# Will this change to a Trainium2 kernel pass its check?

The kernel runs 3 model parts in a row (pe, gru, lumina) on the 8 cores of one Trainium2 chip. It is written with Tile and Bass and kept as a source tree under src/, which a build step joins into one file. The check builds it, runs it in the instruction-level simulator with the race detector on, and compares the outputs with a reference. The source before the change passes.

## The change

~~~diff
--- a/src/common/banks.py
+++ b/src/common/banks.py
@@ -10,7 +10,7 @@
     ("max_first", (1, 2, 3, 4), "att", "att", ("max",)),
     ("score", (3, 4, 5), "att", "att", ("max_first",)),
     ("out", (6, 7), "att", "att", ()),
-    ("mod", (5,), "att", "att", ("score",)),
+    ("mod", (5, 7), "att", "att", ("score", "out")),
     ("own", (1, 2), "att", "att", ("max", "max_first")),
     ("wo0", (0,), "att", "att", ("max",)),
     ("norm0", (1, 2), "att", "att", ("max", "max_first", "own")),
--- a/src/lumina/mod.py
+++ b/src/lumina/mod.py
@@ -1,7 +1,8 @@
 from src.common import banks, vectors
 from src.common.names import ACT, P
 from src.lumina.config import GAIN_A, GAIN_M, KC, SHIFT_A, SHIFT_M
-BANK = banks.of("mod")
+BANKS = banks.of("mod")
+THIRD = 384
 def vector(k, which, c=0, count=1):
     at = KC * which + c
     return k.sb.l_mod[:, :, :].rearrange("p r j -> p (r j)")[:, at : at + count]
@@ -14,21 +15,29 @@
     k.pool.chain(nc.gpsimd.tensor_mul(sb.l_c0[:, :], sb.l_th[:, :], cond))
     k.pool.chain(nc.gpsimd.tensor_add(sb.l_c0[:, :], sb.l_c0[:, :], cond))
     return k.pool.mark(nc.gpsimd.tensor_scalar_mul(sb.l_silu[:, :], sb.l_c0[:, :], 0.5))
-def chunk(k, j, silu):
-    nc, sb = k.nc, k.sb
+def rows(k, silu, marks):
+    nc, sb, n, part = k.nc, k.sb, THIRD, len(marks)
     k.pe.after(k.pool, silu)
+    if part >= 2:
+        k.pe.after(k.act, marks[part - 2])
     for i in range(3):
         k.stream.wait(k.pe, f"l_mod{i}")
+    ps = sb.bank(BANKS[part % 2])[:, 0:n]
     for c in range(KC):
-        inst = nc.tensor.matmul(sb.bank(BANK)[:, j : j + 1], lhsT=sb.l_w_mod[:, c, j * P : (j + 1) * P], rhs=sb.l_silu[:, c : c + 1], start=(c == 0), stop=(c == KC - 1))
-    return inst
-def columns(k, silu, blocks):
-    for j in blocks:
-        inst = chunk(k, j, silu)
+        j, lhs = c % 4, sb.l_silu[:, c : c + 1].broadcast_to([P, 32])
+        rhs = sb.l_w_mod[:, c, part * n : (part + 1) * n]
+        inst = nc.tensor.matmul(ps[32 * j : 32 * j + 32], lhsT=lhs, rhs=rhs, start=c < 4, stop=c >= KC - 4, skip_group_check=True)
+    k.act.after(k.pe, k.pe.mark(inst))
+    marks.append(k.act.mark(nc.scalar.copy(sb.l_mrow[:, part * n : (part + 1) * n], ps)))
+def columns(k, mark):
+    nc, sb = k.nc, k.sb
+    k.pe.after(k.act, mark)
+    for j in range(9):
+        inst = nc.tensor.matmul(sb.bank(BANKS[1])[:, j : j + 1], lhsT=sb.l_mrow[:, j * P : (j + 1) * P], rhs=sb.k_32th[:, :], start=True, stop=True)
     return k.pe.mark(inst)
 def keep(k, mark):
     k.dve.after(k.pe, mark)
-    return k.dve.mark(k.nc.vector.tensor_add(k.sb.l_modown[:, :], k.sb.bank(BANK)[:, 0:9], vectors.col(k, "lumina_b_mod", 0, 9)))
+    return k.dve.mark(k.nc.vector.tensor_add(k.sb.l_modown[:, :], k.sb.bank(BANKS[1])[:, 0:9], vectors.col(k, "lumina_b_mod", 0, 9)))
 def send(k, read, past):
     for line, m in (*past, (k.dve, read)):
         k.pool.after(line, m)
--- a/src/lumina/plan.py
+++ b/src/lumina/plan.py
@@ -11,6 +11,7 @@
     ("l_w_up", W0 + 59904, (P, 12, 512), BF, "gru", "l_ff"),
     ("l_w_down", W0 + 72192, (P, 4, 1536), BF, "gru", "l_down"),
     ("l_silu", 3264, (P, 12), BF, "start", "wo"),
+    ("l_mrow", A0 + 52736, (P, 1152), BF, "att", "att"),
     ("l_modown", 3296, (P, 9), F32, "start", "gru"),
     ("l_mod", 3360, (P, 8, 9), F32, "start", "end"),
     ("l_g1", 3648, (P, 12), F32, "start", "end"),
--- a/src/pe/first.py
+++ b/src/pe/first.py
@@ -1,5 +1,4 @@
 from src.common import banks, rope, vectors
-from src.common.warm import warm
 from src.lumina import mod
 from src.pe import attention, norm, project
 from src.pe.config import CHUNKS, TILES, by_block
@@ -28,18 +27,19 @@
     def turn(self, t):
         norm.turn(self.k, self.n, t, banks.of("tile"), project.BANK_SPARE, IDLE.get(t, 0))
     def bias(self):
-        project.fold_bias(self.k, self.fold, self.loads.qkv, self.loads.early)
+        for load in (self.loads.qkv, self.loads.early):
+            load.done(self.k.pe)
+        project.fold_bias(self.k, self.fold)
+    def columns(self):
+        project.fold_columns(self.k, self.fold)
     def gain(self):
-        project.fold_gain(self.k, self.fold, self.loads.early)
-    def more_gain(self):
-        project.fold_more(self.k, self.fold)
+        project.fold_gain(self.k, self.fold, self.loads.qkv, self.loads.early)
     def ready(self, i):
-        self.k.pe.after(self.k.act, self.fold.bias)
         self.k.pe.after(self.k.act, self.n.copied[min(4 * i + 3, TILES - 1)])
         for pair in self.fold.scaled:
             self.k.pe.after(*pair)
     def product(self, i, which):
-        project.product(self.k, self.p, i, CHUNKS[i], which)
+        project.product(self.k, self.p, i, CHUNKS[i], which, self.fold)
     def value_product(self, i, *tiles):
         self.marks[i] = project.value_product(self.k, self.p, i, CHUNKS[i], tiles)
     def values(self, i):
@@ -74,17 +74,16 @@
     f.stats(3)
     f.scale(2)
     f.turn(2)
+    f.scale(3)
+    f.turn(3)
+    f.gain()
+    f.bias()
     f.stats(4)
-    f.bias()
-    f.scale(3)
-    f.gain()
-    f.turn(3)
-    f.more_gain()
     f.spread(0, 0, 1, 2, 3)
+    f.columns()
     f.stats(5)
     f.scale(4)
     f.stats(6)
-    warm(k, project.BANK_SPARE, 6)
     f.ready(0)
     f.product(0, 1)
     f.turn(4)
--- a/src/pe/layer.py
+++ b/src/pe/layer.py
@@ -39,7 +39,7 @@
         k.pool.after(k.dve, projected.turns[2, 0].raw)
         k.sp.after(k.pool, k.pool.mark(nc.gpsimd.memset(sb.pe_xo[:, 1], 0.0)))
         load.own_rows(k, loads.own)
-        k.stream.each(down, 3, 2)
+        k.stream.each(down, 3, 2, [(k.pe, k.mod)])
     projected.late[2] = load_behind_projections
     def after_maxes():
         own.append(output.Own(k, loads.own, s.wide.read[s.wide.count - 1]))
@@ -47,15 +47,17 @@
         own.append(t)
         products = [lambda m=m: t.products(range(m, m + 2), free) for m in range(0, 8, 2)]
         return [*own[0].calls(), *products, lambda: t.residual(own[0].mark)]
-    def columns(*blocks):
-        k.mod = mod.columns(k, projected.silu, blocks)
-    for i in range(5):
-        projected.beside[i] = lambda i=i: columns(*range(2 * i, min(2 * i + 2, 9)))
-    projected.beside[5] = lambda: read.append(mod.keep(k, k.mod))
+    def columns():
+        k.mod = mod.columns(k, rows[-1])
+        read.append(mod.keep(k, k.mod))
+    rows = []
+    for i in range(3):
+        projected.beside[i] = lambda: mod.rows(k, projected.silu, rows)
+    projected.beside[4] = columns
     attention.run(k, projected, s, after_maxes, read)
     (own, first_tokens), read = own, read[0]
     k.x.off(k.sp, "mix2")
-    k.stream.each(down_last, 2, 8, [(k.pe, k.mod)])
+    k.stream.each(down_last, 2, 8)
     h2, parts = output.run(k, s, own.mark, first_tokens, lambda i, ready: mlp.first_part(k, i, ready), lambda mark, cols: mlp.move_residual(k, mark, cols))
     mod.send(k, read, [h2])
     act = mlp.up(k, h2, parts)
--- a/src/pe/plan.py
+++ b/src/pe/plan.py
@@ -5,16 +5,17 @@
 DN_COLS = 6 * P
 ROWS = (
     ("w_qkv", W_QKV, (P, 3, 8, P), BF, "start", "qkv"),
+    ("w_qkvg", W_DN + 27648, (P, 3, 8, P), BF, "start", "qkv"),
     ("w_o", W_O, (P, 8, 1024), BF, "start", "wo"),
     ("w_up", W_UP, (P, 8, 8, 512), BF, "start", "up"),
     ("w_dn_last", W_DN, (P, 32, 2 * P), BF, "att", "l_wo"),
     ("w_dn", W_DN + 16384, (P, 32, DN_COLS), BF, "att", "down"),
     ("pe_x", X_TILES, (P, 10, 1024), BF, "start", "qkv"),
     ("pe_hT", A0, (P, 8, 1280), BF, "start", "qkv"),
-    ("pe_hn", W_DN + 32768, (P, 4, 1024), BF, "start", "qkv"),
+    ("pe_hn", W_DN + 33792, (P, 4, 1024), BF, "start", "qkv"),
     ("pe_qb", A0 + 20736, (P, 2, 2, 512), BF, "start", "qkv"),
     ("pe_t1", A0 + 26624, (P, 2, 512), BF, "start", "qkv"),
-    ("pe_t2", W_DN + 40960, (P, 2, 512), BF, "start", "qkv"),
+    ("pe_t2", W_DN + 41984, (P, 2, 512), BF, "start", "qkv"),
     ("pe_cvb", A0 + 28672, (P, P), F32, "start", "qkv"),
     ("pe_qa", A0 + 29184, (P, 2, 1280), BF, "start", "att"),
     ("pe_ka", A0 + 34304, (P, 2, 1280), BF, "start", "att"),
@@ -24,7 +25,7 @@
     ("pe_mixall", A0 + 49664, (P, 8, 160), BF, "start", "wo"),
     ("v_bqkv", A0 + 53504, (1, 3, P), BF, "start", "qkv"),
     ("pe_angn", A0 + 52224, (P, 2, 10, 32), BF, "start", "qkv"),
-    ("pe_angx", W_DN + 43008, (P, 8, 2, 32, 2), BF, "start", "qkv"),
+    ("pe_angx", A0 + 42080, (P, 8, 2, 32, 2), BF, "start", "qkv"),
     ("pe_PT0", A0, (P, 10, 512), BF, "att", "att"),
     ("pe_PT1", A0 + 10240, (P, 10, 512), BF, "att", "att"),
     ("pe_m2", A0 + 20480, (P, 2, 4, 2), F32, "att", "att"),
--- a/src/pe/project.py
+++ b/src/pe/project.py
@@ -2,14 +2,12 @@
 from src.common.names import ACT, ALU, P
 from src.pe.config import KC
 BANK_Q, BANK_K, BANKS_TURN, BANK_V, BANK_SPARE = (banks.of(n) for n in ("q", "k", "pair", "v", "spare"))
-BY_ACT, BY_DVE = range(2), (range(2, 4), range(4, KC))
+BY_DVE, BY_POOL = range(5), range(5, KC)
 class Fold:
-    scaled, bias = [], 0
-def fold_bias(k, f, weights, early):
+    scaled, bias, cqk = [], 0, 0
+def fold_bias(k, f):
     nc, sb = k.nc, k.sb
-    weights.done(k.pe)
-    early.done(k.pe)
-    ps, pv = sb.bank(BANK_Q), sb.bank(BANK_K)[:, 0:P]
+    ps, pv = sb.bank(BANKS_TURN[0]), sb.bank(BANKS_TURN[1])[:, 0:P]
     for i in range(2):
         for c in range(KC):
             nc.tensor.matmul(ps[:, i : i + 1], lhsT=sb.w_qkv[:, i, c], rhs=sb.v_ba[:, c : c + 1], start=(c == 0), stop=False)
@@ -20,33 +18,32 @@
     f.v = k.pe.mark(nc.tensor.matmul(pv, lhsT=sb.k_ones[0:1, :], rhs=sb.v_bqkv[:, 2], start=False, stop=True))
     k.act.after(k.pe, f.v)
     f.bias = k.act.mark(nc.scalar.copy(sb.pe_cvb[:, :], pv))
-def fold_gain(k, f, early):
+def fold_columns(k, f):
+    k.dve.after(k.pe, f.qk)
+    f.cqk = k.dve.mark(k.nc.vector.tensor_copy(k.sb.v_cqk[:, :], k.sb.bank(BANKS_TURN[0])[:, 0:2]))
+def fold_gain(k, f, weights, early):
     nc, sb = k.nc, k.sb
     early.done(k.dve)
     gains = k.dve.chain(nc.vector.tensor_copy(sb.v_gaf[:, :], sb.v_ga[:, :]))
-    k.act.after(k.dve, gains)
-    for c in BY_ACT:
-        inst = nc.scalar.activation(out=sb.w_qkv[:, :, c], in_=sb.w_qkv[:, :, c], func=ACT.Copy, scale=sb.v_gaf[:, c : c + 1])
-    f.scaled = [(k.act, k.act.mark(inst))]
-    k.dve.after(k.pe, f.v)
-    nc.vector.tensor_copy(sb.v_cqk[:, :], sb.bank(BANK_Q)[:, 0:2])
-    fold_more(k, f, BY_DVE[0])
-def fold_more(k, f, chunks=BY_DVE[1]):
-    for c in chunks:
-        inst = k.nc.vector.tensor_scalar_mul(k.sb.w_qkv[:, :, c], k.sb.w_qkv[:, :, c], k.sb.v_gaf[:, c : c + 1])
-    f.scaled.append((k.dve, k.dve.mark(inst)))
+    for line, engine, chunks in ((k.dve, nc.vector, BY_DVE), (k.pool, nc.gpsimd, BY_POOL)):
+        weights.done(line)
+        line.after(k.dve, gains)
+        for c in chunks:
+            inst = engine.tensor_scalar_mul(sb.w_qkvg[:, :, c], sb.w_qkv[:, :, c], sb.v_gaf[:, c : c + 1])
+        f.scaled.append((line, line.mark(inst)))
 class Chunks:
     def __init__(self):
         self.raw, self.angled, self.turns, self.values = {}, {}, {}, {}
-def product(k, s, i, chunk, which):
+def product(k, s, i, chunk, which, f):
     nc, sb = k.nc, k.sb
     _, _, t0, n, _, _ = chunk
     ps = sb.bank((BANK_Q, BANK_K)[which])[:, 0:n]
     k.pe.after(k.act, s.raw.get((i - 1, which)))
     for c in range(KC):
-        inst = nc.tensor.matmul(ps, lhsT=sb.w_qkv[:, which, c], rhs=sb.pe_hT[:, c, t0 : t0 + n], start=(c == 0), stop=(c == KC - 1))
+        inst = nc.tensor.matmul(ps, lhsT=sb.w_qkvg[:, which, c], rhs=sb.pe_hT[:, c, t0 : t0 + n], start=(c == 0), stop=(c == KC - 1))
     k.act.after(k.pe, k.pe.mark(inst))
     k.act.after(k.dve, s.angled.get((i - 2, which)))
+    k.act.after(k.dve, f.cqk)
     s.raw[i, which] = k.act.mark(nc.scalar.activation(out=sb.pe_qb[:, i % 2, which, 0:n], in_=ps, func=ACT.Identity, bias=sb.v_cqk[:, which : which + 1], scale=1.0))
 def value_product(k, s, i, chunk, tiles):
     nc, sb = k.nc, k.sb
@@ -56,7 +53,7 @@
     for t in tiles:
         for c in range(KC):
             at = t0 + t * P
-            inst = nc.tensor.matmul(ps[:, t * P : (t + 1) * P], lhsT=sb.pe_hT[:, c, at : at + P], rhs=sb.w_qkv[:, 2, c], start=(c == 0), stop=(c == KC - 1))
+            inst = nc.tensor.matmul(ps[:, t * P : (t + 1) * P], lhsT=sb.pe_hT[:, c, at : at + P], rhs=sb.w_qkvg[:, 2, c], start=(c == 0), stop=(c == KC - 1))
     return k.pe.mark(inst)
 def angled(k, s, i, chunk, tables, which):
     sb = k.sb
~~~

## Review

The diff adds w_qkvg and moves pe_hn, pe_t2 and pe_angx in src/pe/plan.py, and it adds l_mrow in src/lumina/plan.py. At which offsets and over which phases do the neighbours of those tiles lie in src/pe/plan.py?

~~~text
$ cat -n src/pe/plan.py | sed -n '1,80p'
1	from src.common.names import BF, F32, P
2	from src.pe.config import FIRST
3	W_QKV, W_O, W_UP, W_DN, A0 = 4096, 10240, 26624, 92160, 157696
4	X_TILES = W_DN + 45056
5	DN_COLS = 6 * P
6	ROWS = (
7	    ("w_qkv", W_QKV, (P, 3, 8, P), BF, "start", "qkv"),
8	    ("w_o", W_O, (P, 8, 1024), BF, "start", "wo"),
9	    ("w_up", W_UP, (P, 8, 8, 512), BF, "start", "up"),
10	    ("w_dn_last", W_DN, (P, 32, 2 * P), BF, "att", "l_wo"),
11	    ("w_dn", W_DN + 16384, (P, 32, DN_COLS), BF, "att", "down"),
12	    ("pe_x", X_TILES, (P, 10, 1024), BF, "start", "qkv"),
13	    ("pe_hT", A0, (P, 8, 1280), BF, "start", "qkv"),
14	    ("pe_hn", W_DN + 32768, (P, 4, 1024), BF, "start", "qkv"),
15	    ("pe_qb", A0 + 20736, (P, 2, 2, 512), BF, "start", "qkv"),
16	    ("pe_t1", A0 + 26624, (P, 2, 512), BF, "start", "qkv"),
17	    ("pe_t2", W_DN + 40960, (P, 2, 512), BF, "start", "qkv"),
18	    ("pe_cvb", A0 + 28672, (P, P), F32, "start", "qkv"),
19	    ("pe_qa", A0 + 29184, (P, 2, 1280), BF, "start", "att"),
20	    ("pe_ka", A0 + 34304, (P, 2, 1280), BF, "start", "att"),
21	    ("pe_va", A0 + 39424, (P, 10, 2, 66), BF, "start", "att"),
22	    ("pe_cosT", A0 + 44544, (P, 1280), BF, "start", "qkv"),
23	    ("pe_sinT", A0 + 47104, (P, 1280), BF, "start", "qkv"),
24	    ("pe_mixall", A0 + 49664, (P, 8, 160), BF, "start", "wo"),
25	    ("v_bqkv", A0 + 53504, (1, 3, P), BF, "start", "qkv"),
26	    ("pe_angn", A0 + 52224, (P, 2, 10, 32), BF, "start", "qkv"),
27	    ("pe_angx", W_DN + 43008, (P, 8, 2, 32, 2), BF, "start", "qkv"),
28	    ("pe_PT0", A0, (P, 10, 512), BF, "att", "att"),
29	    ("pe_PT1", A0 + 10240, (P, 10, 512), BF, "att", "att"),
30	    ("pe_m2", A0 + 20480, (P, 2, 4, 2), F32, "att", "att"),
31	    ("pe_m1", A0 + 20608, (P, 2, 4), BF, "att", "att"),
32	    ("pe_mixt", A0 + 20672, (P, 4, P), BF, "att", "att"),
33	    ("pe_rl", A0 + 21696, (P, 2, 4), F32, "att", "att"),
34	    ("pe_mix", A0 + 24768, (P, 8, 160), BF, "att", "wo"),
35	    ("pe_xo", A0 + 44544, (P, 2, 1024), BF, "att", "att"),
36	    ("pe_x2e", W_QKV, (P, 8, 160), F32, "att", "up"),
37	    ("pe_x2", A0, (P, 8, 160), F32, "up", "l_wo"),
38	    ("pe_c0", A0 + 21728, (P, 8, FIRST), F32, "att", "wo"),
39	    ("pe_x2b0", A0 + 27328, (P, 8, FIRST), BF, "att", "att"),
40	    ("pe_sq0", A0 + 42080, (P, 8, FIRST), BF, "att", "wo"),
41	    ("pe_h2a", A0 + 43104, (P, 8, FIRST), BF, "att", "wo"),
42	    ("pe_rs0", A0 + 52224, (P, 2, FIRST), F32, "att", "wo"),
43	    ("pe_x2b", A0 + 5120, (P, 8, 96), BF, "wo", "wo"),
44	    ("pe_c", A0 + 7680, (P, 8, 64), F32, "wo", "wo"),
45	    ("pe_cb", A0 + 11776, (P, 8, 32), F32, "wo", "wo"),
46	    ("pe_sq", A0 + 12800, (P, 8, 96), BF, "wo", "wo"),
47	    ("pe_h2", A0 + 15360, (P, 8, 96), BF, "wo", "up"),
48	    ("pe_rstd", A0 + 17920, (P, 2, 96), F32, "wo", "wo"),
49	    ("pe_hid", A0 + 29184, (P, 32, 160), BF, "wo", "l_wo"),
50	    ("pe_y0", A0 + 19200, (P, 8, 160), BF, "down", "l_wo"),
51	    ("pe_y0n", A0 + 21760, (P, 2, 1024), BF, "down", "l_wo"),
52	)
~~~

By src/pe/plan.py, w_qkvg ends at W_DN+33792, pe_hn at W_DN+41984 and pe_t2 at W_DN+44032, under pe_x at W_DN+45056; pe_angx ends at A0+44128, between pe_va and pe_cosT. l_mrow covers A0+52736 to A0+55040, over pe_angn and v_bqkv of an earlier phase. Which other rows of src/lumina/plan.py lie there, and where is l_w_mod?

~~~text
$ cat -n src/lumina/plan.py | sed -n '1,60p'
1	from src.common.names import BF, F32, P
2	from src.pe.plan import A0, W_DN
3	W0 = 68608
4	V0 = 4096
5	L0, L1 = A0, A0 + 29184 + 18048
6	ROWS = (
7	    ("l_w_qkv", W0, (P, 12, 576), BF, "down", "l_qkv"),
8	    ("l_w_o", W0 + 13824, (P, 2, 1536), BF, "down", "l_wo"),
9	    ("l_w_mod", W_DN, (P, 12, 1152), BF, "start", "qkv"),
10	    ("l_w_gate", W0 + 47616, (P, 12, 512), BF, "gru", "l_ff"),
11	    ("l_w_up", W0 + 59904, (P, 12, 512), BF, "gru", "l_ff"),
12	    ("l_w_down", W0 + 72192, (P, 4, 1536), BF, "gru", "l_down"),
13	    ("l_silu", 3264, (P, 12), BF, "start", "wo"),
14	    ("l_modown", 3296, (P, 9), F32, "start", "gru"),
15	    ("l_mod", 3360, (P, 8, 9), F32, "start", "end"),
16	    ("l_g1", 3648, (P, 12), F32, "start", "end"),
17	    ("l_g2", 3712, (P, 12), F32, "start", "end"),
18	    ("l_th", 3776, (P, 12), F32, "start", "gru"),
19	    ("l_c0", 3872, (P, 12), F32, "start", "gru"),
20	    ("l_nT", L0 + 25856, (P, 6, 32), BF, "l_in", "l_in"),
21	    ("l_cx", L0 + 26240, (P, 6, 32), F32, "l_in", "l_in"),
22	    ("l_sqx", L0 + 27008, (P, 6, 32), BF, "l_in", "l_in"),
23	    ("l_rx", L0 + 27392, (P, 2, 32), F32, "l_in", "l_in"),
24	    ("l_nall", L0 + 7680, (P, 8, 6, 32), BF, "up", "l_qkv"),
25	    ("l_sh", 3936, (P, 12), BF, "start", "end"),
26	    ("l_brow", W0 + 22272, (P, 576), BF, "gru", "l_qkv"),
27	    ("l_f0", L0 + 5120, (P, 576), F32, "gru", "l_in"),
28	    ("l_f1", L0 + 10752, (P, 576), F32, "gru", "l_in"),
29	    ("l_f2", L0 + 13056, (P, 576), F32, "gru", "l_in"),
30	    ("l_f3", L0 + 15360, (P, 576), F32, "gru", "l_in"),
31	    ("l_f4", L0 + 52480, (P, 576), F32, "gru", "l_in"),
32	    ("l_f5", W0 + 19968, (P, 576), F32, "gru", "l_in"),
33	    ("l_xT", L1, (P, 12, 32), BF, "l_in", "l_wo"),
34	    ("l_angx", W0 + 84480, (P, 8, 2, 32, 2), BF, "gru", "l_in"),
35	    ("l_angn", L0 + 7424, (P, 2, 2, 32), BF, "up", "l_in"),
36	    ("l_cosT", W0 + 86784, (P, 256), BF, "gru", "l_qkv"),
37	    ("l_sinT", W0 + 87296, (P, 256), BF, "gru", "l_qkv"),
38	    ("l_recv", V0, (P, 8, 384), BF, "l_in", "l_down"),
39	    ("l_h2all", V0 + 6144, (P, 8, 12, 32), BF, "l_in", "l_ff"),
40	    ("l_sq", V0 + 18432, (P, 3, 256), BF, "l_qkv", "l_qkv"),
41	    ("l_rs", V0 + 19968, (P, 3, 256), F32, "l_qkv", "l_qkv"),
42	    ("l_ln", V0 + 23040, (P, 3, 256), F32, "l_qkv", "l_qkv"),
43	    ("l_qg", V0 + 26112, (P, 3, 256), BF, "l_qkv", "l_qkv"),
44	    ("l_t1", V0 + 27648, (P, 3, 256), BF, "l_qkv", "l_qkv"),
45	    ("l_t2", V0 + 29184, (P, 3, 256), BF, "l_qkv", "l_qkv"),
46	    ("l_qa", W_DN + 19456, (P, 3, 256), BF, "gru", "l_att"),
47	    ("l_ka", W_DN + 20992, (P, 3, 256), BF, "gru", "l_att"),
48	    ("l_va", W_DN + 22528, (P, 2, 3, 128), BF, "gru", "l_att"),
49	    ("l_PT", V0 + 35328, (P, 3, 2, 256), BF, "l_att", "l_att"),
50	    ("l_lnr", V0 + 38400, (P, 2, 256), F32, "l_att", "l_att"),
51	    ("l_rl", V0 + 40448, (P, 2, 256), F32, "l_att", "l_att"),
52	    ("l_m2", V0 + 42496, (P, 6), BF, "l_att", "l_att"),
53	    ("l_mix", V0 + 42528, (P, 2, 256), BF, "l_in", "l_wo"),
54	    ("l_send", V0 + 43552, (P, 8, 12, 32), BF, "l_wo", "l_down"),
55	    ("l_x2", V0 + 18432, (P, 12, 32), F32, "l_wo", "l_down"),
56	    ("l_x2b", V0 + 19968, (P, 12, 32), BF, "l_wo", "l_wo"),
57	    ("l_c", V0 + 20736, (P, 12, 32), F32, "l_wo", "l_wo"),
58	    ("l_sq2", V0 + 22272, (P, 12, 32), BF, "l_wo", "l_wo"),
59	    ("l_rstd", V0 + 23040, (P, 2, 32), F32, "l_wo", "l_wo"),
60	    ("l_rsall", V0 + 33536, (P, 8, 32), F32, "l_in", "l_ff"),
~~~

l_w_mod covers W_DN to W_DN+27648 and w_qkvg starts at its end, so they do not meet; l_w_mod shares bytes with w_dn_last and w_dn. l_mrow meets pe_angn at A0+52736 and v_bqkv, whose last readers stay open. The layer.py hunk moves the k.mod wait from the down_last loads to the down loads: in which order are k.mod, the loads and the beside calls set in src/pe/layer.py?

~~~text
$ cat -n src/pe/layer.py | sed -n '1,80p'
1	from src.common import consts, tables, vectors
2	from src.common.lines import Batch
3	from src.gru import layer as gru_layer
4	from src.lumina import layer as lumina_layer
5	from src.lumina import load as lumina_load
6	from src.lumina import mod
7	from src.pe import attention, first, load, mlp, output
8	from src.pe.config import TILES
9	class Loads:
10	    def __init__(self, k):
11	        tc = k.tc
12	        self.early, self.late, self.consts, self.qkv = (Batch(tc, n) for n in ("early", "late", "consts", "qkv"))
13	        self.angles, self.own = Batch(tc, "angles"), Batch(tc, "own")
14	        self.x = [Batch(tc, f"x{t}") for t in range(TILES)]
15	def start(k):
16	    loads = Loads(k)
17	    load.x_and_weights(k, loads.x, loads.qkv, lambda: vectors.load_early(k, loads.early))
18	    consts.load(k, loads.consts)
19	    tables.use(k, tables.GATES)
20	    load.angles(k, loads.angles)
21	    k.pid = k.nc.partition_id()
22	    for key, out, in_ in lumina_load.mod_weights(k):
23	        k.stream.push(key, out, in_)
24	    vectors.load_late(k, loads.late)
25	    return loads
26	def run(k):
27	    nc, sb = k.nc, k.sb
28	    loads = start(k)
29	    loads.x[TILES - 1].done(k.sp)
30	    down, down_last = load.down_weights(k)
31	    for key, out, in_ in (*load.output_weights(k), *load.up_weights(k)):
32	        k.stream.push(key, out, in_)
33	    projected, s = first.run(k, loads)
34	    own, read = [], []
35	    def load_behind_projections():
36	        k.sp.after(k.pe, projected.last)
37	        k.sp.after(k.pe, projected.turns[2, 0].turned)
38	        k.sp.after(k.dve, projected.turns[2, 0].raw)
39	        k.pool.after(k.dve, projected.turns[2, 0].raw)
40	        k.sp.after(k.pool, k.pool.mark(nc.gpsimd.memset(sb.pe_xo[:, 1], 0.0)))
41	        load.own_rows(k, loads.own)
42	        k.stream.each(down, 3, 2)
43	    projected.late[2] = load_behind_projections
44	    def after_maxes():
45	        own.append(output.Own(k, loads.own, s.wide.read[s.wide.count - 1]))
46	        t, free = output.Tokens(k, 0, k.dve), [s.narrow.read[s.narrow.count - 1]]
47	        own.append(t)
48	        products = [lambda m=m: t.products(range(m, m + 2), free) for m in range(0, 8, 2)]
49	        return [*own[0].calls(), *products, lambda: t.residual(own[0].mark)]
50	    def columns(*blocks):
51	        k.mod = mod.columns(k, projected.silu, blocks)
52	    for i in range(5):
53	        projected.beside[i] = lambda i=i: columns(*range(2 * i, min(2 * i + 2, 9)))
54	    projected.beside[5] = lambda: read.append(mod.keep(k, k.mod))
55	    attention.run(k, projected, s, after_maxes, read)
56	    (own, first_tokens), read = own, read[0]
57	    k.x.off(k.sp, "mix2")
58	    k.stream.each(down_last, 2, 8, [(k.pe, k.mod)])
59	    h2, parts = output.run(k, s, own.mark, first_tokens, lambda i, ready: mlp.first_part(k, i, ready), lambda mark, cols: mlp.move_residual(k, mark, cols))
60	    mod.send(k, read, [h2])
61	    act = mlp.up(k, h2, parts)
62	    tables.use(k, tables.GATES)
63	    for line in (k.act, k.dve):
64	        k.x.departed(line, k.x.so_far())
65	        k.x.off(line, "mix2")
66	    gru_layer.prefetch(k, lumina_load.projection_weights(k))
67	    lumina_layer.prefetch_early(k)
68	    k.gains = mod.gains(k)
69	    entry = gru_layer.Entry(k, gru_layer.small_loads(k, [(k.pe, k.up_done[0])]))
70	    angles = lumina_layer.Angles(k)
71	    y = mlp.down(k, act, entry.chunk)
72	    return y, entry, angles
~~~

The same diff hunks hang mod.rows and mod.columns on projected.beside, and attention.run receives projected. Where in src/pe/attention.py are the beside and late calls issued?

~~~text
$ cat -n src/pe/attention.py | sed -n '60,135p'
60	    return k.sb.bank(BANKS_OUT[job[1]])[:, 0 : tiles * EACH].rearrange("p (t e) -> p t e", e=EACH)
61	def value(k, s, job, t, tiles):
62	    sb, (j, h) = k.sb, job
63	    n = CHUNKS[j][3]
64	    probs, out = (sb.pe_PT0, sb.pe_PT1)[h], outputs(k, job)
65	    if t == 0:
66	        k.pe.after(k.dve, s.divided.get((j - 1, h)))
67	        for pair in s.kept.get(j - 1, ()) if h == 1 else ():
68	            k.pe.after(*pair)
69	    for u in range(t, t + tiles):
70	        inst = softmax.weigh_unit(k, out, sb.pe_va[:, u, h, 0:EACH], probs[:, u, 0:n], s.scored[job, t], u == 0, u == TILES - 1)
71	    s.weighed[j, h, t + tiles - 1] = k.pe.mark(inst)
72	def divide(k, s, job):
73	    sb, (j, h) = k.sb, job
74	    out = outputs(k, job)
75	    tiles = out.shape[1]
76	    rec = sb.pe_rl[:, h, 0:tiles]
77	    k.dve.after(k.pe, s.weighed[j, h, TILES - 1])
78	    k.dve.after(k.pe, s.turned.get(j - 1))
79	    k.dve.chain(k.nc.vector.reciprocal(rec, out[:, :, 64]))
80	    wide = rec.unsqueeze(2).broadcast_to([P, tiles, 64])
81	    s.divided[job] = k.dve.mark(k.nc.vector.tensor_mul(sb.pe_mixt[:, 0:tiles, 64 * h : 64 * h + 64], out[:, :, 0:64], wide))
82	def turn(k, s, j):
83	    sb, tiles = k.sb, CHUNKS[j][3] // P
84	    k.pe.after(k.dve, s.divided[j, 1])
85	    for t in range(tiles):
86	        inst = k.nc.tensor.transpose(turned(k, j, t), sb.pe_mixt[:, t], sb.k_ident[:, :])
87	    s.turned[j] = k.pe.mark(inst)
88	def turned(k, j, t):
89	    bank, at = (BANKS_OUT[1 - t], 0) if j == LAST else (BANKS_OUT[1], t)
90	    return k.sb.bank_bf(bank)[:, at * P : (at + 1) * P]
91	def keep(k, s, j):
92	    sb, nc, (_, _, _, n, each, own) = k.sb, k.nc, CHUNKS[j]
93	    s.kept[j] = []
94	    parts = ((0, 1, k.act, nc.scalar.copy), (1, 1, k.dve, nc.vector.tensor_copy)) if j == LAST else ((0, n // P, k.dve, nc.vector.tensor_copy),)
95	    for t, tiles, line, copy in parts:
96	        owners = P // each
97	        src = k.sb.bank_bf(BANKS_OUT[1 - t])[:, 0 : tiles * P].rearrange("p (c w) -> p c w", w=each)
98	        line.after(k.pe, s.turned[j])
99	        s.kept[j].append((line, line.mark(copy(sb.pe_mix[:, owners * t : owners * (t + tiles), own : own + each], src))))
100	    for pair in s.kept[j]:
101	        k.pool.after(*pair)
102	    k.x.scatter(f"mix{j}", sb.pe_mixall[:, :, own : own + each], sb.pe_mix[:, :, own : own + each], apart=j == LAST)
103	def begin(k, p, n):
104	    for which in range(2):
105	        p.turns[0, which].hold(k.pe)
106	    k.pe.after(k.pool, p.blank)
107	    k.pe.after(k.act, n.copied[TILES - 1])
108	    return State(k)
109	def run(k, p, s, after_maxes, read):
110	    for i in (1, 2):
111	        p.turns[i, 1].hold(k.pe)
112	    for which in range(2):
113	        k.pe.after(k.act, p.raw[2, which])
114	    k.pe.after(*s.early_ring.read[s.early_ring.count - 1])
115	    tables.use(k, tables.ATTENTION)
116	    maxes = s.maxes
117	    units = [unit for job in JOBS for unit in units_of(job)]
118	    later, last = defaultdict(list), []
119	    for call in p.beside:
120	        maxes.pop(0)()
121	        call()
122	    k.pe.after(*s.wide_first.read[s.wide_first.count - 1])
123	    k.pe.after(k.dve, read[0])
124	    beside = len(maxes)
125	    for i in range(len(units) + 2 + TURN):
126	        for call in later[i]:
127	            call()
128	        if i < len(units):
129	            score(k, s, *units[i])
130	        if i in p.late:
131	            p.late[i]()
132	        while maxes and len(maxes) > beside - (i + 1 - WAIT) * beside / (len(units) - SPARE - WAIT):
133	            maxes.pop(0)()
134	            if not maxes:
135	                last = after_maxes()
~~~

attention.py lines 119 to 123 run every beside call after one maxes call, then make PE wait for read[0]. Where is beside built in src/pe/first.py, and what stands at index 3 and 5?

~~~text
$ cat -n src/pe/first.py | sed -n '1,80p'
1	from src.common import banks, rope, vectors
2	from src.common.warm import warm
3	from src.lumina import mod
4	from src.pe import attention, norm, project
5	from src.pe.config import CHUNKS, TILES, by_block
6	IDLE = {0: 6, 1: 4}
7	def blank(k, i):
8	    sb, j, h = k.sb, i // 2 % 2, i % 2
9	    cols = slice(640 * j, 640 * j + 640)
10	    part, value = ((sb.pe_qa[64:128, h, cols], 0.0), (sb.pe_ka[64:128, h, cols], 1.0), (sb.pe_va[:, :, :, 64:65], 1.0))[i // 4]
11	    k.pool.after(k.pool, k.pool.n)
12	    return k.pool.chain(k.nc.gpsimd.memset(part, value))
13	class First:
14	    def __init__(self, k, loads):
15	        self.k, self.loads, self.n, self.p = k, loads, norm.Norm(), project.Chunks()
16	        self.angles, self.fold, self.marks, self.tables = rope.Tables(k.sb.pe_angx, project.BANK_SPARE), project.Fold(), {}, {}
17	    def stats(self, *tiles):
18	        for t in tiles:
19	            norm.stats(self.k, self.n, t, self.loads.x[t])
20	            norm.rows(self.k, self.n, t)
21	            if t <= 3:
22	                self.blank(t + 2)
23	    def blank(self, *parts):
24	        for i in parts:
25	            self.p.blank = blank(self.k, i)
26	    def scale(self, t):
27	        norm.scale(self.k, self.n, t)
28	    def turn(self, t):
29	        norm.turn(self.k, self.n, t, banks.of("tile"), project.BANK_SPARE, IDLE.get(t, 0))
30	    def bias(self):
31	        project.fold_bias(self.k, self.fold, self.loads.qkv, self.loads.early)
32	    def gain(self):
33	        project.fold_gain(self.k, self.fold, self.loads.early)
34	    def more_gain(self):
35	        project.fold_more(self.k, self.fold)
36	    def ready(self, i):
37	        self.k.pe.after(self.k.act, self.fold.bias)
38	        self.k.pe.after(self.k.act, self.n.copied[min(4 * i + 3, TILES - 1)])
39	        for pair in self.fold.scaled:
40	            self.k.pe.after(*pair)
41	    def product(self, i, which):
42	        project.product(self.k, self.p, i, CHUNKS[i], which)
43	    def value_product(self, i, *tiles):
44	        self.marks[i] = project.value_product(self.k, self.p, i, CHUNKS[i], tiles)
45	    def values(self, i):
46	        project.values(self.k, self.p, i, CHUNKS[i], self.marks[i], self.fold.bias)
47	    def spread(self, i, *parts):
48	        sb, c = self.k.sb, CHUNKS[i]
49	        self.loads.angles.done(self.k.pool)
50	        jobs = [(sb.pe_angn[:, a, c[0] : c[0] + c[1]], by_block(out, c)) for a, out in enumerate((sb.pe_cosT, sb.pe_sinT))]
51	        self.make = self.angles.spread(self.k, jobs, parts)
52	    def table(self, i):
53	        self.tables[i] = self.make()
54	    def vectors(self):
55	        k = self.k
56	        k.pe.after(k.act, self.angles.copied)
57	        k.cols = vectors.turn(k, self.loads.late, project.BANK_SPARE)
58	        self.p.silu = mod.condition(k, (k.pool, k.cols))
59	        self.angles.copied = k.act.n
60	    def angled(self, i, which):
61	        project.angled(self.k, self.p, i, CHUNKS[i], self.tables[i], which)
62	    def summed(self, i, which, line=None, bank=None):
63	        project.summed(self.k, self.p, i, CHUNKS[i], which, line or self.k.act, bank)
64	def run(k, loads):
65	    f = First(k, loads)
66	    loads.consts.done(k.pe)
67	    f.blank(0, 1)
68	    f.stats(0, 1)
69	    f.scale(0)
70	    f.turn(0)
71	    f.stats(2)
72	    f.scale(1)
73	    f.turn(1)
74	    f.stats(3)
75	    f.scale(2)
76	    f.turn(2)
77	    f.stats(4)
78	    f.bias()
79	    f.scale(3)
80	    f.gain()
~~~

The attention.py lines 60 to 135 use s.maxes, s.wide_first and s.early_ring without showing their waits, and they use softmax. Which banks and which readers does src/common/softmax.py order, and on which engine do its maxima run?

~~~text
$ cat -n src/common/softmax.py | sed -n '1,60p'
1	from src.common.names import ACT, AXIS, P
2	class Pass:
3	    def __init__(self, banks):
4	        self.banks, self.count, self.written, self.read = banks, 0, {}, {}
5	    def take(self, k):
6	        u = self.count
7	        self.count += 1
8	        if u >= len(self.banks):
9	            k.pe.after(*self.read[u - len(self.banks)])
10	        return u, self.banks[u % len(self.banks)]
11	def max_unit(k, ring, q, keys, k0, n, out):
12	    nc = k.nc
13	    u, bank = ring.take(k)
14	    ps = k.sb.bank(bank, -(-n // 512))
15	    for at in range(0, n, 512):
16	        m = min(512, n - at)
17	        inst = nc.tensor.matmul(ps[:, at : at + m], lhsT=q, rhs=keys[:, k0 + at : k0 + at + m], start=True, stop=True)
18	    ring.written[u] = k.pe.mark(inst)
19	    k.dve.after(k.pe, ring.written[u])
20	    ring.read[u] = (k.dve, k.dve.mark(nc.vector.reduce_max(out=out, in_=ps[:, 0:n], axis=AXIS.X)))
21	def max_rows(k, m, mark, count, ring, q_row, copier):
22	    nc = k.nc
23	    u, bank = ring.take(k)
24	    ps = k.sb.bank(bank)[:, 0 : count * P]
25	    k.pe.after(k.dve, mark)
26	    for i in range(count):
27	        lhs = m[:, i : i + 1].broadcast_to([P, P])
28	        inst = nc.tensor.matmul(ps[:, i * P : (i + 1) * P], lhsT=lhs, rhs=k.sb.k_minus[:, :], start=True, stop=True)
29	    ring.written[u] = k.pe.mark(inst)
30	    copier.after(k.pe, ring.written[u])
31	    copy = nc.scalar.copy if copier is k.act else nc.vector.tensor_copy
32	    ring.read[u] = (copier, copier.mark(copy(q_row, ps[64:65])))
33	    return ring.read[u][1]
34	def score_unit(k, ring, q, keys, n, scale, probs, probs_free):
35	    nc = k.nc
36	    u, bank = ring.take(k)
37	    ps = k.sb.bank(bank)[:, 0 : len(keys) * n].rearrange("p (t n) -> p t n", n=n)
38	    for t, tile in enumerate(keys):
39	        inst = nc.tensor.matmul(ps[:, t], lhsT=tile, rhs=q, start=True, stop=True)
40	    ring.written[u] = k.pe.mark(inst)
41	    k.act.after(k.pe, ring.written[u])
42	    k.act.after(*probs_free)
43	    ring.read[u] = (k.act, k.act.mark(nc.scalar.activation(out=probs, in_=ps, func=ACT.Exp, scale=scale)))
44	    return ring.read[u][1]
45	def value_unit(k, out, values, probs, probs_mark, first, last):
46	    k.pe.after(k.act, probs_mark)
47	    return k.pe.mark(k.nc.tensor.matmul(out, lhsT=values, rhs=probs, start=first, stop=last))
48	def weigh_unit(k, out, values, probs, mark, first, last):
49	    k.pe.after(k.act, mark)
50	    for t in range(out.shape[1]):
51	        inst = k.nc.tensor.matmul(out[:, t], lhsT=probs[:, t * P : (t + 1) * P], rhs=values, start=first and t == 0, stop=last, skip_group_check=True)
52	    return inst
53	def halves(odd):
54	    return (slice(64, 128), slice(0, 64)) if odd else (slice(0, 64), slice(64, 128))
55	def log(k, out, sums):
56	    return k.nc.scalar.activation(out=out, in_=sums, func=ACT.Ln)
57	def inverse(k, out, logs):
58	    return k.nc.scalar.activation(out=out, in_=logs, func=ACT.Exp, scale=-1.0)
~~~

The banks hunk adds bank 7 to mod with out as an allowed sharer. Which other rows of src/common/banks.py hold banks 5 and 7, and over which phases?

~~~text
$ cat -n src/common/banks.py | sed -n '1,60p'
1	from src.common.stages import STAGES
2	ROWS = (
3	    ("tile", (0, 1), "start", "qkv", ()),
4	    ("q", (2,), "start", "qkv", ()),
5	    ("k", (3,), "start", "qkv", ()),
6	    ("pair", (4, 5), "start", "qkv", ()),
7	    ("v", (6,), "start", "qkv", ()),
8	    ("spare", (7,), "start", "qkv", ()),
9	    ("max", (0, 1, 2), "att", "att", ()),
10	    ("max_first", (1, 2, 3, 4), "att", "att", ("max",)),
11	    ("score", (3, 4, 5), "att", "att", ("max_first",)),
12	    ("out", (6, 7), "att", "att", ()),
13	    ("mod", (5,), "att", "att", ("score",)),
14	    ("own", (1, 2), "att", "att", ("max", "max_first")),
15	    ("wo0", (0,), "att", "att", ("max",)),
16	    ("norm0", (1, 2), "att", "att", ("max", "max_first", "own")),
17	    ("wo1", (0,), "wo", "wo", ()),
18	    ("norm1", (1, 2), "wo", "wo", ()),
19	    ("up0", (3, 4, 0, 1), "wo", "up", ("wo1", "norm1")),
20	    ("wo2", (5,), "wo", "wo", ()),
21	    ("norm2", (6, 7), "wo", "wo", ()),
22	    ("up", (2, 5, 6, 7), "up", "up", ()),
23	    ("down", (0, 1, 2, 3), "down", "down", ()),
24	    ("rows0", (4, 7), "gru_out", "gru_out", ()),
25	    ("gate_rx", (0, 1), "gru", "gru", ()),
26	    ("gate_z", (2, 3), "gru", "gru", ()),
27	    ("gate_h", (4,), "gru", "gru", ()),
28	    ("state", (5, 6), "down", "gru", ()),
29	    ("warm_gru", (7,), "gru", "gru", ()),
30	    ("shift", (7, 3), "gru", "gru", ("gate_z", "warm_gru")),
31	    ("angles", (1,), "gru", "gru", ("gate_rx",)),
32	    ("late", (1, 3), "gru", "gru_out", ("gate_rx", "gate_z", "shift", "angles")),
33	    ("norm_x", (0, 2), "gru_out", "l_in", ()),
34	    ("rows1_late", (5,), "gru_out", "l_in", ()),
35	    ("down_last", (5,), "l_in", "l_qkv", ("rows1_late",)),
36	    ("warm_in", (3,), "l_in", "l_in", ()),
37	    ("pack", (0, 1, 2), "l_qkv", "l_qkv", ()),
38	    ("mean", (3, 4), "l_qkv", "l_qkv", ()),
39	    ("l_v", (6, 7), "l_qkv", "l_qkv", ()),
40	    ("l_score", (0, 1, 2), "l_att", "l_att", ()),
41	    ("l_max", (3, 4, 6), "l_att", "l_att", ()),
42	    ("l_out", (3, 4, 5), "l_att", "l_att", ("l_max",)),
43	    ("l_row", (7, 2), "l_att", "l_att", ("l_score",)),
44	    ("warm_att", (7,), "l_att", "l_att", ("l_row",)),
45	    ("early", (7,), "l_att", "l_att", ("l_row", "warm_att")),
46	    ("part", (0, 1, 2, 6), "l_wo", "l_wo", ()),
47	    ("sum", (7, 0), "l_wo", "l_wo", ("part",)),
48	    ("rows1_early", (2,), "l_wo", "l_wo", ("part",)),
49	    ("l_norm", (3, 4), "l_wo", "l_wo", ()),
50	    ("warm_wo2", (5,), "l_wo", "l_wo", ()),
51	    ("down_late", (5,), "l_wo", "l_wo", ("warm_wo2",)),
52	    ("shift2", (6,), "l_wo", "l_wo", ("part",)),
53	    ("rows0_late", (6,), "l_wo", "l_wo", ("part", "shift2")),
54	    ("gate", (0, 2), "l_ff", "l_ff", ()),
55	    ("gated", (1, 6), "l_ff", "l_ff", ()),
56	    ("part2", (3, 4, 5, 7), "l_down", "l_down", ()),
57	    ("sum2", (0, 6), "l_down", "l_down", ()),
58	    ("rows2", (1, 2, 3, 4), "l_down", "l_down", ("part2",)),
59	)
60	def checked(rows):
~~~

banks.py shows bank 5 in pair and bank 7 in spare, both from start to qkv, and softmax.py shows max_unit read back by DVE on its own ring banks; first.py to line 80 shows spare used by the tables and vectors, but not beside. Which last calls of first.run read banks 4, 5 and 7, and what is beside?

~~~text
$ cat -n src/pe/first.py | sed -n '80,159p'
80	    f.gain()
81	    f.turn(3)
82	    f.more_gain()
83	    f.spread(0, 0, 1, 2, 3)
84	    f.stats(5)
85	    f.scale(4)
86	    f.stats(6)
87	    warm(k, project.BANK_SPARE, 6)
88	    f.ready(0)
89	    f.product(0, 1)
90	    f.turn(4)
91	    f.product(0, 0)
92	    f.scale(5)
93	    f.turn(5)
94	    f.table(0)
95	    f.stats(7)
96	    f.spread(1, 0, 1)
97	    f.scale(6)
98	    f.turn(6)
99	    f.value_product(0, 0, 1)
100	    f.stats(8)
101	    f.spread(1, 2, 3)
102	    f.scale(7)
103	    f.turn(7)
104	    f.value_product(0, 2, 3)
105	    f.angled(0, 1)
106	    f.angled(0, 0)
107	    f.stats(9)
108	    f.scale(8)
109	    f.summed(0, 1)
110	    f.summed(0, 0, k.dve)
111	    f.table(1)
112	    f.spread(2, 0, 1, 2, 3)
113	    f.blank(6, 7, 8)
114	    f.ready(1)
115	    f.product(1, 1)
116	    f.turn(8)
117	    f.scale(9)
118	    f.turn(9)
119	    f.angled(1, 1)
120	    f.product(1, 0)
121	    s = attention.begin(k, f.p, f.n)
122	    s.early(k, 2)
123	    f.summed(1, 1)
124	    f.table(2)
125	    f.ready(2)
126	    f.product(2, 1)
127	    f.angled(1, 0)
128	    s.early(k, 2)
129	    f.values(0)
130	    f.summed(1, 0)
131	    f.product(2, 0)
132	    f.angled(2, 1)
133	    s.early(k, 1)
134	    f.vectors()
135	    f.summed(2, 1)
136	    s.early(k, 1)
137	    f.value_product(1, 0, 1)
138	    s.early(k, 2)
139	    f.value_product(1, 2, 3)
140	    f.values(1)
141	    p = f.p
142	    k.norms, p.tables = f.n, f.tables[2]
143	    def value_product():
144	        f.value_product(2, 0, 1)
145	        p.last = f.marks[2]
146	    def queries():
147	        f.angled(2, 0)
148	        k.pe.after(k.pool, k.cols)
149	        f.summed(2, 0, bank=project.BANK_SPARE)
150	    none = lambda: None
151	    p.beside = [*(none,) * 6, value_product]
152	    p.late = {0: queries, 1: lambda: f.values(2)}
153	    return p, s
~~~

beside in first.py is a list of six empty calls and value_product, so index 3 and 5 are legal. queries (late[0]) waits PE for k.cols before summed on spare. Which waits order banks 4 and 5 in angled and summed, and which mark keeps them after the fold?

~~~text
$ cat -n src/pe/project.py | sed -n '36,110p'
36	        inst = k.nc.vector.tensor_scalar_mul(k.sb.w_qkv[:, :, c], k.sb.w_qkv[:, :, c], k.sb.v_gaf[:, c : c + 1])
37	    f.scaled.append((k.dve, k.dve.mark(inst)))
38	class Chunks:
39	    def __init__(self):
40	        self.raw, self.angled, self.turns, self.values = {}, {}, {}, {}
41	def product(k, s, i, chunk, which):
42	    nc, sb = k.nc, k.sb
43	    _, _, t0, n, _, _ = chunk
44	    ps = sb.bank((BANK_Q, BANK_K)[which])[:, 0:n]
45	    k.pe.after(k.act, s.raw.get((i - 1, which)))
46	    for c in range(KC):
47	        inst = nc.tensor.matmul(ps, lhsT=sb.w_qkv[:, which, c], rhs=sb.pe_hT[:, c, t0 : t0 + n], start=(c == 0), stop=(c == KC - 1))
48	    k.act.after(k.pe, k.pe.mark(inst))
49	    k.act.after(k.dve, s.angled.get((i - 2, which)))
50	    s.raw[i, which] = k.act.mark(nc.scalar.activation(out=sb.pe_qb[:, i % 2, which, 0:n], in_=ps, func=ACT.Identity, bias=sb.v_cqk[:, which : which + 1], scale=1.0))
51	def value_product(k, s, i, chunk, tiles):
52	    nc, sb = k.nc, k.sb
53	    _, _, t0, n, _, _ = chunk
54	    ps = sb.bank(BANK_V)[:, 0:n]
55	    k.pe.after(k.dve, s.values.get(i - 1))
56	    for t in tiles:
57	        for c in range(KC):
58	            at = t0 + t * P
59	            inst = nc.tensor.matmul(ps[:, t * P : (t + 1) * P], lhsT=sb.pe_hT[:, c, at : at + P], rhs=sb.w_qkv[:, 2, c], start=(c == 0), stop=(c == KC - 1))
60	    return k.pe.mark(inst)
61	def angled(k, s, i, chunk, tables, which):
62	    sb = k.sb
63	    _, _, t0, n, _, _ = chunk
64	    cols, before = slice(t0, t0 + n), s.turns.get((i - 1, which))
65	    k.dve.after(k.act, tables)
66	    s.angled[i, which] = rope.products(
67	        k, sb.pe_qb[:, i % 2, which, 0:n], (k.act, s.raw[i, which]), sb.pe_cosT[:, cols], sb.pe_sinT[:, cols],
68	        sb.pe_t1[:, which, 0:n], sb.pe_t2[:, which, 0:n], before.turned if before else None,
69	    )
70	def summed(k, s, i, chunk, which, line, bank=None):
71	    sb = k.sb
72	    _, _, t0, n, _, _ = chunk
73	    cols, dst, before = slice(t0, t0 + n), (sb.pe_qa, sb.pe_ka)[which], s.turns.get((i - 1, which))
74	    if before:
75	        before.hold(k.pe)
76	    outs = [(slice(0, 64), dst[0:64, 0, cols], line), (slice(64, 128), dst[0:64, 1, cols], line)]
77	    bank = BANKS_TURN[which] if bank is None else bank
78	    s.turns[i, which] = rope.add(k, s.angled[i, which], bank, n, sb.pe_t1[:, which, 0:n], sb.pe_t2[:, which, 0:n], outs)
79	def values(k, s, i, chunk, mark, bias):
80	    nc, sb = k.nc, k.sb
81	    _, _, t0, n, _, _ = chunk
82	    a, tiles = t0 // P, n // P
83	    ps = sb.bank(BANK_V)[:, 0:n].rearrange("p (t h f) -> p t h f", h=2, f=64)
84	    add = sb.pe_cvb[:, :].rearrange("p (h f) -> p h f", h=2).unsqueeze(1).broadcast_to([P, tiles, 2, 64])
85	    k.dve.after(k.pe, mark)
86	    k.dve.after(k.act, bias)
87	    s.values[i] = k.dve.mark(nc.vector.tensor_tensor(out=sb.pe_va[:, a : a + tiles, :, 0:64], in0=ps, in1=add, op=ALU.add))
~~~

project.py shows each next writer of banks 4 and 5, summed, behind a DVE angled mark, which follows the ACT raw mark and so both fold copies. Still open: other users of the pair and spare banks, the k_32th constant, 32-row matmuls, and other tiles near l_mrow. Which lines of src/ name them?

~~~text
$ grep -rnE 'banks\.of\("(pair|spare|tile|score|out)"|BANKS_TURN|k_32th|32 \* j|mod_weights|FIRST =|EARLY|early_ring|A0 \+ 5[2-9]|21[0-9]{4}|20[7-9][0-9]{3}|"v_late|turn\(k, loads|def turn|tensor_copy\(k\.sb\.v_' src
src/pe/first.py:28:    def turn(self, t):
src/pe/first.py:29:        norm.turn(self.k, self.n, t, banks.of("tile"), project.BANK_SPARE, IDLE.get(t, 0))
src/pe/norm.py:30:def turn(k, s, t, banks, spare, idle):
src/pe/config.py:9:FIRST = 64
src/pe/layer.py:22:    for key, out, in_ in lumina_load.mod_weights(k):
src/pe/mlp.py:95:    def turn(self, chunks):
src/pe/project.py:4:BANK_Q, BANK_K, BANKS_TURN, BANK_V, BANK_SPARE = (banks.of(n) for n in ("q", "k", "pair", "v", "spare"))
src/pe/project.py:77:    bank = BANKS_TURN[which] if bank is None else bank
src/pe/plan.py:25:    ("v_bqkv", A0 + 53504, (1, 3, P), BF, "start", "qkv"),
src/pe/plan.py:26:    ("pe_angn", A0 + 52224, (P, 2, 10, 32), BF, "start", "qkv"),
src/pe/plan.py:42:    ("pe_rs0", A0 + 52224, (P, 2, FIRST), F32, "att", "wo"),
src/pe/attention.py:6:BANKS_NARROW, BANKS_WIDE, BANKS_FIRST = banks.of("max")[:1], banks.of("max")[1:2], banks.of("max_first")[::2]
src/pe/attention.py:7:BANKS_SCORE, BANKS_OUT, BANKS_EARLY = banks.of("score"), banks.of("out"), banks.of("tile")
src/pe/attention.py:12:EARLY = 2
src/pe/attention.py:17:        self.score_ring, self.early_ring = softmax.Pass(BANKS_SCORE), softmax.Pass(BANKS_EARLY)
src/pe/attention.py:21:            first, second, finish = max_units(k, self, job, i < EARLY)
src/pe/attention.py:22:            self.first += first if i < EARLY else []
src/pe/attention.py:23:            units = second if i < EARLY else [unit for pair in zip(first, second) for unit in pair]
src/pe/attention.py:38:        ring = ((s.early_ring if early else s.narrow), (s.wide if s.score_ring.count else s.wide_first))[i]
src/pe/attention.py:82:def turn(k, s, j):
src/pe/attention.py:88:def turned(k, j, t):
src/pe/attention.py:114:    k.pe.after(*s.early_ring.read[s.early_ring.count - 1])
src/gru/state.py:8:def turn_part(k, part, matrix, parity, first, last):
src/gru/state.py:33:def turn(k, g, s, zh, new, between):
src/gru/steps.py:17:        inst = k.nc.tensor.matmul(out[32 * j : 32 * j + 32, 0:n], lhsT=lhs, rhs=rhs, start=start, stop=stop, skip_group_check=True)
src/gru/load.py:20:            at = 32 * j + 16 * twice
src/common/consts.py:9:    ("k_32th", 3968, (P, 1), BF, "start", "end"),
src/common/consts.py:27:    nc.gpsimd.memset(sb.k_32th[:, :], 1 / 32)
src/common/rope.py:14:    def turn(self, k, jobs, spread):
src/common/vectors.py:49:def turn(k, batch, bank):
src/lumina/project.py:52:def turn(k, i, mark):
src/lumina/fold.py:27:                out = sb.bank(bank)[32 * j : 32 * j + 32, 0:n]
src/lumina/fold.py:49:        rows, by = sb.l_brow[:, at : at + n], sb.k_32th[:, :].broadcast_to([P, out.shape[1] if turned else P])
src/lumina/load.py:10:def mod_weights(k):
~~~

BANKS_TURN stays in project.py; attention.py takes early banks from tile, wide_first from max_first[::2]; gru/steps.py line 17 has the 32-row pattern with skip_group_check; k_32th is a Pool memset in consts.py. Still open is the room for l_mrow up to A0+55040. Which att or start-to-end rows and which limit does src/common hold there?

~~~text
$ grep -rnE '^    \("[a-z]+_?[A-Za-z0-9_]*", .*"(start|att|wo)", "(att|wo|up|gru|end|l_[a-z]+|down)"\)|[Ll]imit|LIMIT|SIZE|212992|208 \*|V_?AT|V0 =|OFFSET' src/common
src/common/consts.py:5:    ("k_mats", 0, (P, 4, P), BF, "start", "end"),
src/common/consts.py:6:    ("k_minus", 1024, (P, P), BF, "start", "end"),
src/common/consts.py:7:    ("k_neghalf", 3200, (P, 1), F32, "start", "end"),
src/common/consts.py:8:    ("k_eps", 3232, (P, 2), F32, "start", "end"),
src/common/consts.py:9:    ("k_32th", 3968, (P, 1), BF, "start", "end"),
src/common/vectors.py:16:    ("v_rows", 1792, (P, P), BF, "start", "att"),
src/common/vectors.py:17:    ("v_cols", 2048, (P, P), F32, "start", "end"),
src/common/vectors.py:18:    ("v_bols", 2560, (P, 8), F32, "start", "end"),
src/common/vectors.py:19:    ("v_bdls", 2592, (P, 8), F32, "start", "end"),
src/common/vectors.py:20:    ("v_ba", 2624, (P, 8), BF, "start", "end"),
src/common/vectors.py:21:    ("v_ga", 1536, (P, 8), BF, "start", "end"),
src/common/vectors.py:22:    ("v_gaf", 1568, (P, 8), F32, "start", "end"),
src/common/vectors.py:23:    ("v_cqk", 2656, (P, 2), F32, "start", "end"),
src/common/vectors.py:24:    ("v_st", 1600, (P, 3, 2, 6), F32, "start", "end"),
src/common/vectors.py:25:    ("v_mv", 1760, (P, 3, 2), F32, "start", "end"),
src/common/vectors.py:26:    ("v_rs", 3840, (P, 3), F32, "start", "end"),
~~~

consts.py and vectors.py rows lie below byte 4096, k_32th at 3968 for the whole run; that grep showed no memory limit, so the room at A0+55040 stays open, though v_bqkv already reaches A0+54272 and l_f4 A0+54784. Which engines read bank 7 in vectors.turn, and does the k.cols mark follow them?

~~~text
$ cat -n src/common/vectors.py | sed -n '27,75p'
27	)
28	def col(k, name, i=0, count=1):
29	    at, rows = COL[name]
30	    assert i + count <= rows
31	    return k.sb.v_cols[:, at + i : at + i + count]
32	def rows_of(ap):
33	    flat = ap[:, :].flatten() if len(ap.shape) == 2 else ap[:]
34	    return flat.rearrange("(r p) -> r p", p=P)
35	def load_early(k, batch):
36	    sb, ins, engine = k.sb, k.ins, k.nc.sync
37	    batch.load(engine, sb.v_ga[:, :], ins["pe_g_a"][:].rearrange("(p c) -> p c", c=8))
38	    batch.load(engine, sb.v_ba[:, :], ins["pe_b_a"][:].rearrange("(p c) -> p c", c=8))
39	    for i, name in enumerate(("pe_b_q", "pe_b_k", "pe_b_v")):
40	        batch.load(engine, sb.v_bqkv[:, i], ins[name][:].rearrange("(r p) -> r p", r=1))
41	def load_late(k, batch):
42	    ins, engine = k.ins, k.nc.sync
43	    for name, n in LIST:
44	        batch.load(engine, k.sb.v_rows[COL[name][0] : COL[name][0] + n, :], rows_of(ins[name]))
45	    for name, a, b in HEADS:
46	        at = COL[name][0]
47	        for i, src in enumerate((a, b)):
48	            batch.load(engine, k.sb.v_rows[at : at + 1, 64 * i : 64 * i + 64], ins[src][:].rearrange("(r p) -> r p", r=1))
49	def turn(k, batch, bank):
50	    nc, sb = k.nc, k.sb
51	    n = N_ALL
52	    ps = sb.bank_bf(bank)[:, 0:n]
53	    batch.done(k.pe)
54	    k.act.after(k.pe, k.pe.mark(nc.tensor.transpose(ps, sb.v_rows[0:n, :], sb.k_ident[0:n, 0:n])))
55	    k.pool.after(k.act, k.act.mark(nc.scalar.copy(sb.v_cols[:, 0:n], ps)))
56	    nc.gpsimd.tensor_mul(sb.v_bols[:, :], col(k, "pe_b_o", 0, 8), col(k, "pe_ls_a", 0, 8))
57	    return k.pool.chain(nc.gpsimd.tensor_mul(sb.v_bdls[:, :], col(k, "pe_b_down", 0, 8), col(k, "pe_ls_m", 0, 8)))
~~~

vectors.py lines 54 to 57 show ACT alone reading that transpose in bank 7, and k.cols is a Pool mark behind Pool's wait on the copy. mod.rows waits for the later silu mark, so bank 7 is free. Open are the memory limit, rope.py internals and the stream helper. Does the check agree with a pass?

## Verdict

1. The change scales w_qkv into w_qkvg, folds biases on banks 4 and 5, and builds the modulation from rows on banks 5 and 7 through l_mrow.
2. Memory: w_qkvg starts where l_w_mod ends (W_DN+27648); pe_hn, pe_t2 and pe_x follow apart. pe_angx (A0+42080 to 44128) fits between pe_va and pe_cosT. l_mrow starts at A0+52736, where pe_rs0 (FIRST=64) ends. Its limit, A0+55040, was not checked; open, likely within range.
3. Fold banks: before, ready waited for f.bias and DVE read bank Q. Now ACT waits for cqk before raw; angled (DVE) waits for raw, and summed, the next writer of banks 4 and 5, takes the angled mark. The internals of rope.add were not read.
4. Bank 5: attention.run holds turns[1,1] and turns[2,1]. Part 2 waits for marks[0]; columns wait for marks[2].
5. Bank 7: the ACT copy in vectors.turn precedes k.cols and silu on Pool, for which rows waits. keep is waited for at line 123, before queries and the outputs.
6. Loads: all modulation matmuls stand in beside before value_product, whose mark is projected.last, for which SP waits; the same mark covers w_qkvg. k.mod is set by then.
7. Values: four 32-row groups, each started and stopped once, times 1/32 over 128 rows give the sum. BF16 rounding of l_mrow weighs most, and likely stays within tolerance.

Forecast: passes.

## The check

~~~text
tile_stack_pe_gru_lumina.py: 47 modules, 2395 lines
Relative error of output 0 in the simulator: 2.945e-03
Relative error of output 1 in the simulator: 4.072e-03
Relative error of output 2 in the simulator: 4.579e-03
1 passed
~~~

## What the pass rests on

The run passed, so the check agreed, and l_mrow fitted; the internals of rope.add stay unread. In mod.columns the wait of PE for rows[-1] guards l_mrow. Do the maxes calls between beside[2] and beside[4] make PE wait for a later ACT mark, which would cover that wait?

~~~text
$ cat -n src/pe/attention.py | sed -n '1,59p'
1	from collections import defaultdict
2	from src.common import banks, softmax, tables
3	from src.common.names import AXIS, P
4	from src.pe.config import CHUNKS, SCALE, TILES
5	PIECES = ((0, 512), (512, 768))
6	BANKS_NARROW, BANKS_WIDE, BANKS_FIRST = banks.of("max")[:1], banks.of("max")[1:2], banks.of("max_first")[::2]
7	BANKS_SCORE, BANKS_OUT, BANKS_EARLY = banks.of("score"), banks.of("out"), banks.of("tile")
8	JOBS = [(j, h) for j in range(len(CHUNKS)) for h in range(2)]
9	LAST = len(CHUNKS) - 1
10	EACH = 65
11	WAIT, SPARE = 2, 11
12	EARLY = 2
13	DIVIDE, TURN = 1, 2
14	class State:
15	    def __init__(self, k):
16	        self.narrow, self.wide, self.wide_first = (softmax.Pass(slots) for slots in (BANKS_NARROW, BANKS_WIDE, BANKS_FIRST))
17	        self.score_ring, self.early_ring = softmax.Pass(BANKS_SCORE), softmax.Pass(BANKS_EARLY)
18	        self.rows, self.scored, self.weighed, self.divided, self.turned, self.kept = {}, {}, {}, {}, {}, {}
19	        self.first, self.maxes, row = [], [], None
20	        for i, job in enumerate(JOBS):
21	            first, second, finish = max_units(k, self, job, i < EARLY)
22	            self.first += first if i < EARLY else []
23	            units = second if i < EARLY else [unit for pair in zip(first, second) for unit in pair]
24	            self.maxes += [*units[:2], *([row] if row else []), *units[2:]]
25	            row = finish
26	        self.maxes += [lambda: None, row]
27	    def early(self, k, count):
28	        for _ in range(count):
29	            self.first.pop(0)()
30	def max_units(k, s, job, early):
31	    sb, nc = k.sb, k.nc
32	    j, h = job
33	    _, _, t0, n, _, _ = CHUNKS[j]
34	    tiles = n // P
35	    m, marks = sb.pe_m1[:, h, 0:tiles], []
36	    def unit(t, i):
37	        k0, width = PIECES[i]
38	        ring = ((s.early_ring if early else s.narrow), (s.wide if s.score_ring.count else s.wide_first))[i]
39	        softmax.max_unit(k, ring, sb.pe_qa[:, h, t0 + t * P : t0 + (t + 1) * P], sb.pe_ka[:, h], k0, width, sb.pe_m2[:, h, t, i : i + 1])
40	        if (t, i) == (tiles - 1, 1):
41	            k.dve.after(*ring.read[ring.count - 1])
42	            marks.append(k.dve.mark(nc.vector.reduce_max(out=m, in_=sb.pe_m2[:, h, 0:tiles], axis=AXIS.X)))
43	    def finish():
44	        s.rows[job] = k.act, softmax.max_rows(k, m, marks[0], tiles, s.narrow, sb.pe_qa[64:65, h, t0 : t0 + n], k.act)
45	    return [lambda t=t: unit(t, 0) for t in range(tiles)], [lambda t=t: unit(t, 1) for t in range(tiles)], finish
46	def units_of(job):
47	    tiles = 512 // CHUNKS[job[0]][3]
48	    return [(job, t, tiles) for t in range(0, TILES, tiles)]
49	def score(k, s, job, t, tiles):
50	    sb, (j, h) = k.sb, job
51	    _, _, t0, n, _, _ = CHUNKS[j]
52	    probs = (sb.pe_PT0, sb.pe_PT1)[h]
53	    if t == 0:
54	        k.pe.after(*s.rows[job])
55	    free = (k.pe, s.weighed.get((j - 1, h, t + tiles - 1)))
56	    keys = [sb.pe_ka[:, h, u * P : (u + 1) * P] for u in range(t, t + tiles)]
57	    s.scored[job, t] = softmax.score_unit(k, s.score_ring, sb.pe_qa[:, h, t0 : t0 + n], keys, n, SCALE, probs[:, t : t + tiles, 0:n], free)
58	def outputs(k, job):
59	    tiles = CHUNKS[job[0]][3] // P
~~~

The lines showed no such cover: wide_first waits in max_unit are on DVE, and the only ACT row copy, finish, enters maxes after the first two units of the second job, past beside[4] if the first job has four tiles, as CHUNKS likely has. Does removing the rows[-1] wait make the check fail?

In mod.columns the wait of PE for rows[-1] guards two things: the PE reads of l_mrow behind the three ACT copies, and the PE writes to bank 7 behind the ACT copy of part 1. The wait in mod.rows for part 2 reaches only marks[0]. In the max_unit calls in between, PE waits for DVE. Without the wait nothing read orders ACT's last two copies before PE's columns, so a data race on l_mrow or bank 7 should be reported.

~~~diff
--- a/src/lumina/mod.py
+++ b/src/lumina/mod.py
@@ -31,7 +31,6 @@
     marks.append(k.act.mark(nc.scalar.copy(sb.l_mrow[:, part * n : (part + 1) * n], ps)))
 def columns(k, mark):
     nc, sb = k.nc, k.sb
-    k.pe.after(k.act, mark)
     for j in range(9):
         inst = nc.tensor.matmul(sb.bank(BANKS[1])[:, j : j + 1], lhsT=sb.l_mrow[:, j * P : (j + 1) * P], rhs=sb.k_32th[:, :], start=True, stop=True)
     return k.pe.mark(inst)
~~~

The build should succeed and the simulator's race detector should stop the run with RaceCondition, between ACT's copy for part 1 or part 2 and PE's column matmuls, on l_mrow or on bank 7.

~~~text
tile_stack_pe_gru_lumina.py: 47 modules, 2394 lines
E   concourse.bass_interp.WorkerRaceCondition: Worker process crashed during simulation: 1 (exit code 1), 2 (exit code 1), 3 (exit code 1), 4 (exit code 1), 5 (exit code 1), 6 (exit code 1), 7 (exit code 1), 8 (exit code 1)
E   Worker 1 raised bass_rust.PsumBankConflict: PSUM bank conflict (core 0): PE WRITE(psum_banks) and the earlier Activation READ(psum_banks) both use PSUM bank 7, partitions 0-31, and nothing orders them: the earlier instruction is Activation instruction #37 and engine PE is only synchronized with Activation instructions through #36. Two engines may not access one 2048-byte PSUM bank within the same 32-partition quadrant at the same time, reads included and whether or not their bytes overlap (here partitions 0-127 on Activation and 0-127 on PE): the bank is one single-ported RAM per partition and the hardware does not arbitrate. On trn2 the NEFF runs to completion and NRT reports TRAINIUM_NC_ERROR_TYPE_PSUM_COLLISION (NRT_EXEC_COMPLETED_WITH_ERR, code 1004), a colliding read can return corrupted data and a colliding Activation or DVE write is mostly dropped; measured for every pairing of a PE write, an Activation read or write and a DVE read or write in one block, clean across quadrants and across banks. Order the two with a semaphore wait, or put them on different banks. (neuron-cc
E   Prior Instruction I-942 : ACT TensorCopy wait:S[line_pe]>=43 out=[dt.bfloat16@timed_kernel/l_mrow_182_set+384:[[1152, 128], [1, 384]]] in=[dt.float32@psum_banks_set+3584:[[4096, 128], [1, 384]]]  update:S[line_act]++1 layer=timed_kernel
E   Current Instruction I-975 :  PE Matmult out=[dt.float32@psum_banks_set+3584:[[4096, 128], [1, 1]]] in=[dt.bfloat16@timed_kernel/k_32th_98_set:[[1, 128], [1, 1]], dt.bfloat16@timed_kernel/l_mrow_182_set:[[1152, 128], [1, 128]]] start_tensor_calc=True stop_tensor_calc=True tile_size=(128, 128) tile_position=(0, 0)  layer=timed_kernel
E   Prior READ AP: PhysicalAccessPattern(ap=[[4096, 128], [1, 384]], offset=3584, dtype=dt.float32, dynamic_ap_info=None, memref='psum_banks', memsetref='psum_banks_set', shape_register=None, bass_ap=None)
E   Current WRITE AP: PhysicalAccessPattern(ap=[[4096, 128], [1, 1]], offset=3584, dtype=dt.float32, dynamic_ap_info=None, memref='psum_banks', memsetref='psum_banks_set', shape_register=None, bass_ap=None)
E   Prior Instruction Traceback:
E     File "test_sim_stack_pe_gru_lumina.py", line 1161, in test_tile_stack_pe_gru_lumina
E       _rtest()
E     File "test_sim_stack_pe_gru_lumina.py", line 867, in test_tile_stack_pe_gru_lumina
E       _ret = tile_stack_pe_gru_lumina_kernel(tc, ins, outs)
E     File "src/main.py:35, in tile_stack_pe_gru_lumina_kernel
E       schedule__run(k)
E     File "src/schedule.py:15, in schedule__run
E       schedule__stages(k)
E     File "src/schedule.py:21, in schedule__stages
E       y, entry, angles = pe_layer__run(k)
E     File "src/pe/layer.py:57, in pe_layer__run
E       pe_attention__run(k, projected, s, after_maxes, read)
E     File "src/pe/attention.py:121, in pe_attention__run
E       call()
E     File "src/pe/layer.py:55, in <lambda>
E       projected.beside[i] = lambda: lumina_mod__rows(k, projected.silu, rows)
E     File "src/lumina/mod.py:31, in lumina_mod__rows
E       marks.append(k.act.mark(nc.scalar.copy(sb.l_mrow[:, part * n : (part + 1) * n], ps)))
E   Current Instruction Traceback:
E     File "test_sim_stack_pe_gru_lumina.py", line 1161, in test_tile_stack_pe_gru_lumina
E       _rtest()
E     File "test_sim_stack_pe_gru_lumina.py", line 867, in test_tile_stack_pe_gru_lumina
E       _ret = tile_stack_pe_gru_lumina_kernel(tc, ins, outs)
E     File "src/main.py:35, in tile_stack_pe_gru_lumina_kernel
E       schedule__run(k)
E     File "src/schedule.py:15, in schedule__run
E       schedule__stages(k)
E     File "src/schedule.py:21, in schedule__stages
E       y, entry, angles = pe_layer__run(k)
E     File "src/pe/layer.py:57, in pe_layer__run
E       pe_attention__run(k, projected, s, after_maxes, read)
E     File "src/pe/attention.py:121, in pe_attention__run
E       call()
...
E       k.mod = lumina_mod__columns(k, rows[-1])
E     File "src/lumina/mod.py:35, in lumina_mod__columns
E       inst = nc.tensor.matmul(sb.bank(lumina_mod__BANKS[1])[:, j : j + 1], lhsT=sb.l_mrow[:, j * common_names__P : (j + 1) * common_names__P], rhs=sb.k_32th[:, :], start=True, stop=True)
E   (The other workers' errors are in this exception's `raised`, and on stderr.)
1 failed
~~~

## Why

In src/lumina/mod.py, columns makes PE wait for rows[-1], the mark of ACT's third copy into l_mrow. ACT's second copy, which reads bank 7, carries an earlier mark of line_act, so the same wait puts PE's column writes to bank 7 behind it. With the wait the check passed. With only that wait removed, worker 1 raised PsumBankConflict on bank 7: PE was synchronized with ACT through #36, and the copy was #37. The runs do not isolate the wait's guard on l_mrow, nor the new bias fold or the tile placement.

To carry away: where PE wrote again to a bank that another engine had read for the modulation, the versions that passed had PE wait for a mark at or after that read, and the version without that wait on bank 7 failed.

Read before the verdict: src/pe/plan.py:1-80, src/lumina/plan.py:1-60, src/pe/layer.py:1-80, src/pe/attention.py:60-135, src/pe/first.py:1-80, src/common/softmax.py:1-60, src/common/banks.py:1-60, src/pe/first.py:80-159, src/pe/project.py:36-110, src/common/vectors.py:27-75.
